# Will this change to a Trainium2 kernel pass its check?

The kernel runs 3 model parts in a row (w2v, aftf, olmo1) on the 8 cores of one Trainium2 chip. It is written with Tile and Bass and kept as a source tree under src/, which a build step joins into one file. The check builds it, runs it in the instruction-level simulator with the race detector on, and compares the outputs with a reference. The source before the change passes.

## The change

~~~diff
--- a/src/aftf/mix.py
+++ b/src/aftf/mix.py
@@ -24,12 +24,13 @@
     for r in range(4):
         step = nc.tensor.matmul(K.A.bank(bank)[:, 128 * r : 512], lhsT=src[:, r, :], rhs=K.A["nearT"][:, columns(r)], start=r == 0, stop=r == 3, skip_group_check=True)
     return s.pe.tick(step)
-def run(K):
+def run(K, loads=()):
     nc, a = K.nc, K.A
     vec, m = a["vec2"], a["negmax"]
     heT, hvT, sig, heN, hvN, rden = (a[n] for n in ("heT", "hvT", "sig", "heN", "hvN", "rden"))
     with section(K, "mix") as s:
         k, full = project(K, s, 0, "wk2", a["bkrow"][:, :])
+        K.stream.put(K, s, loads, full)
         s.dve.wait(full)
         top = s.dve.tick(nc.vector.tensor_reduce(out=m[:, 4:5], in_=k, axis=AX.X, op=ALU.max, negate=True))
         s.act.wait(top)
@@ -43,14 +44,13 @@
         gate = s.act.tick(nc.scalar.activation(out=sig[:, :], in_=q, func=ACTF.Sigmoid, bias=vec[:, BQ : BQ + 1], scale=1.0))
         hv = flip(K, s, a.half(0)[:, 0:512], hvT, hvN, both)
         s.dve.wait(weigh(K, s, 4, heN, he))
-        part = s.dve.tick(nc.vector.reciprocal(rden[:, :], a.bank(4)))
+        s.dve.wait(s.dve.tick(nc.vector.reciprocal(rden[:, :], a.bank(4))), gate)
+        part = s.dve.tick(nc.vector.tensor_tensor(out=rden[:, :], in0=rden[:, :], in1=sig[:, :], op=ALU.mult))
         s.dve.wait(weigh(K, s, 5, hvN, hv), part)
-        part = s.dve.tick(nc.vector.tensor_tensor(out=rden[:, :], in0=rden[:, :], in1=a.bank(5), op=ALU.mult))
-        s.dve.wait(part, gate)
         dst = a["mix2_s"][:, :, :].rearrange("p s (h i) -> p h s i", h=2)
         for h in range(2):
             two = lambda t: t[:, 256 * h : 256 * h + 256].rearrange("p (s i) -> p s i", i=32)
-            step = nc.vector.tensor_tensor(out=dst[:, h], in0=two(rden), in1=two(sig), op=ALU.mult)
+            step = nc.vector.tensor_tensor(out=dst[:, h], in0=two(rden), in1=two(a.bank(5)), op=ALU.mult)
         s.dve.tick(step)
         s.last(s.pe, a["x1_d"], a["wk2"], a["wv2"], a["wq2"], a["bkrow"], a["ones"], a["ident"], a["nearT"])
         s.last(s.dve, heT, hvT, sig, heN, hvN, rden, a["mix2_s"], vec, m, *a.pair[0:3])
--- a/src/common/exchange.py
+++ b/src/common/exchange.py
@@ -10,16 +10,19 @@
         K.round = (cc, iter(cc.sems))
         yield
         assert next(K.round[1], None) is None, "the round has transfers left"
-def send(K, dst, src, **how):
+def send(K, dst, src, later, **how):
     cc, sems = K.round
     arrived = next(sems)
     with K.nc.named_scope("send_" + src.tensor.name):
         inc = cc.remote_dma_broadcast_einops(dst, src, remote_sem=arrived, **how)
+        if later:
+            return lambda: cc.wait_inc(arrived, inc, acquire=[dst], block_collective=True)
         cc.wait_inc(arrived, inc, acquire=[dst])
-def gather(K, dst, src):
-    send(K, dst, src, repeat="R p c -> S p R c")
-def scatter(K, dst, src):
-    send(K, dst, src, rearrange="R p S c -> S p R c")
+def gather(K, dst, src, later=False):
+    flat = src if len(src.shape) == 2 else src.rearrange("p k t -> p (k t)")
+    return send(K, dst, flat, later, repeat="R p c -> S p R c")
+def scatter(K, dst, src, later=False):
+    return send(K, dst, src, later, rearrange="R p S c -> S p R c")
 def to_root(K, dst, parts):
     cc, sems = K.round
     arrived = next(sems)
--- a/src/common/mlp.py
+++ b/src/common/mlp.py
@@ -49,7 +49,7 @@
     with section(K, f"mlp_{p.hid}_{len(ups)}{len(downs)}") as s:
         banks = Banks(K, s)
         if beside:
-            beside.into(s)
+            beside.into(s, (4,))
         for other, steps in ((None, up(K, s, p, banks, ups)), (beside, down(K, s, p, banks, downs))):
             for _ in steps:
                 if banks.i == 1:
--- a/src/common/project.py
+++ b/src/common/project.py
@@ -1,6 +1,6 @@
 from src.common import norms
 from src.common.section import section
-from src.common.types import ALU
+from src.common.types import ACTF, ALU
 def matmuls(K, p):
     nc, a, T = K.nc, K.A, p.T
     mix, w = a[p.mix], a[p.w]
@@ -28,16 +28,23 @@
         s.last(s.pool, x, a[p.scratch], a["power"], a[p.after])
 def columns(K, p):
     nc, a, T = K.nc, K.A, p.T
-    z, h, vec, ps = a[p.z], a[p.h], a[p.vec], a.half(p.bank + 2)
+    z, h, vec = a[p.z], a[p.h], a[p.vec]
     with section(K, "columns_" + p.h) as s:
-        for k in range(8):
-            x = z[p.at : p.at + T, :].rearrange("p (f k) -> p f k", k=8)[:, :, k]
-            step = nc.tensor.transpose(ps[:, T * k : T * k + T], x, a["ident"][p.at : p.at + T, p.at : p.at + T])
-        s.dve.wait(s.pe.tick(step))
-        for k in range(8):
-            s1, s2 = vec[:, p.gain + k : p.gain + k + 1], vec[:, p.bias + k : p.bias + k + 1]
-            step = nc.vector.tensor_scalar(out=h[:, k, :], in0=ps[:, T * k : T * k + T], scalar1=s1, scalar2=s2, op0=ALU.mult, op1=ALU.add)
-        s.dve.tick(step)
+        for half, clock in enumerate((s.dve, s.act)):
+            ps = a.half(p.bank + 2 + half)
+            for k in range(4):
+                x = z[p.at : p.at + T, :].rearrange("p (f k) -> p f k", k=8)[:, :, 4 * half + k]
+                step = nc.tensor.transpose(ps[:, T * k : T * k + T], x, a["ident"][p.at : p.at + T, p.at : p.at + T])
+            clock.wait(s.pe.tick(step))
+            for k in range(4):
+                c = 4 * half + k
+                g, b = vec[:, p.gain + c : p.gain + c + 1], vec[:, p.bias + c : p.bias + c + 1]
+                out, in_ = h[:, c, :], ps[:, T * k : T * k + T]
+                if half:
+                    step = nc.scalar.activation(out=out, in_=in_, func=ACTF.Identity, bias=b, scale=g)
+                else:
+                    step = nc.vector.tensor_scalar(out=out, in0=in_, scalar1=g, scalar2=b, op0=ALU.mult, op1=ALU.add)
+            clock.tick(step)
+            s.last(clock, h, vec, a.pair[p.bank // 2 + 1])
         s.last(s.pe, z, a["ident"])
-        s.last(s.dve, h, vec, a.pair[p.bank // 2 + 1])
 
--- a/src/common/stream.py
+++ b/src/common/stream.py
@@ -1,5 +1,5 @@
 from src.common.section import section, whole
-RING = 4
+RING = 8
 class Stream:
     def __init__(self, tc):
         self.ring = [tc.alloc_semaphore(f"load{i}") for i in range(RING)]
--- a/src/olmo1/gateup.py
+++ b/src/olmo1/gateup.py
@@ -1,6 +1,6 @@
 from src.common.section import section
 from src.common.types import ACTF, ALU
-def quarter(K, q):
+def quarter(K, q, loads=()):
     nc, a = K.nc, K.A
     z, hid = a["z3_d"], a[f"hid3_s{q}"]
     names = (f"gate{q}", f"upw{q}")
@@ -12,6 +12,8 @@
                     lhsT = a[w][:, c // 8, c % 8, 128 * j : 128 * j + 128]
                     step = nc.tensor.matmul(ps[:, i, 0:256], lhsT=lhsT, rhs=z[:, :, 32 * c : 32 * c + 32], start=c == 0, stop=c == 15)
                 full = s.pe.tick(step)
+                if s.pe.n == 1:
+                    K.stream.put(K, s, loads, full)
                 if i == 0:
                     s.act.wait(full)
                     ready = s.act.tick(nc.scalar.activation(out=sg[:, :], in_=ps[:, 0, 0:256], func=ACTF.Silu))
--- a/src/olmo1/plan.py
+++ b/src/olmo1/plan.py
@@ -1,11 +1,11 @@
 from src.common.types import BF16, F32
 KB = 1024
-GATE_AT = (0, 46, 86, 70)
-DOWN_AT = (26, 34, 181, 143)
+GATE_AT = (0, 46, 86, 26)
+DOWN_AT = (70, 78, 181, 143)
 PLAN = {
-    **{f"gate{i}": (GATE_AT[i] * KB, (128, 2, 8, 256), BF16, (2, 2, 12, 13)[i], 16) for i in range(4)},
-    **{f"upw{i}": (GATE_AT[i] * KB + 8 * KB, (128, 2, 8, 256), BF16, (2, 2, 12, 13)[i], 16) for i in range(4)},
-    **{f"dn{i}": (DOWN_AT[i] * KB, (128, 8, 2, 256), BF16, (15, 15, 14, 14)[i], 17) for i in range(4)},
+    **{f"gate{i}": (GATE_AT[i] * KB, (128, 2, 8, 256), BF16, (2, 2, 12, 15)[i], 16) for i in range(4)},
+    **{f"upw{i}": (GATE_AT[i] * KB + 8 * KB, (128, 2, 8, 256), BF16, (2, 2, 12, 15)[i], 16) for i in range(4)},
+    **{f"dn{i}": (DOWN_AT[i] * KB, (128, 8, 2, 256), BF16, (13, 13, 14, 14)[i], 17) for i in range(4)},
     "z3_s": (67 * KB, (128, 16, 32), BF16, 15, 16),
     "z3_d": (135 * KB, (128, 8, 512), BF16, 11, 16),
     "sel": (44 * KB, (32, 224), BF16, 14, 17),
--- a/src/schedule.py
+++ b/src/schedule.py
@@ -25,21 +25,17 @@
     A, B, (C, D), P = GROUP["A"], GROUP["B"], aftf_groups.STRIPES, aftf_groups.PROJECT
     load_(K, "first", load.first(K))
     load.vectors(K)
-    load.biases(K)
-    load_(K, "heads", aftf_load.positions(K) + load.heads(K))
+    load_(K, "heads", load.heads(K) + aftf_load.positions(K) + load.kept(K))
     consts.make(K)
-    with exchange.round_of(K, 7, "h0_d0", "h0_d1", "mixA_d", "mixB_d", "hA_d", "pA_d0", "pA_d1"):
-        w2v_enter.run(K, 0)
+    with exchange.round_of(K, 6, "h0_1", "mixA_d", "mixB_d", "hA_d", "pA_d0", "pA_d1"):
         load.cast(K, 0, 16)
-        for b in range(2):
-            project.columns(K, w2v_enter.COLUMNS[b])
-            gather_rows(K, f"h0_d{b}", f"h0_s{b}")
-            if b == 0:
-                w2v_enter.run(K, 1)
+        w2v_enter.run(K)
+        gather(K, "h0_1", "h0_s")
+        load.biases(K)
         load.cast(K, 16, 39)
+        qkv.run(K, 0)
+        near.run(K)
         load.residual(K)
-        near.run(K)
-        qkv.run(K, 0)
         qkv.run(K, 1, load.second(K) + aftf_load.early(K))
         aftf_load.vectors(K)
         olmo1_load.vectors(K)
@@ -51,14 +47,14 @@
         project.matmuls(K, A)
         project.norm(K, A)
         project.columns(K, A)
-        gather_rows(K, "hA_d", "hA_s")
+        gather(K, "hA_d", "hA_s")
         attend.steps(K, both, 5)
         mlp.run(K, A, range(4), loads=olmo1_load.gate_up(K, 0) + olmo1_load.gate_up(K, 1))
         mlp.run(K, A, downs=range(4), beside=both)
+        scatter(K, "mixB_d", "mixB_s")
         scatter(K, "pA_d0", "pA_s0")
         mlp.run(K, A, downs=range(4, 8))
         scatter(K, "pA_d1", "pA_s1")
-        scatter(K, "mixB_d", "mixB_s")
         aftf_load.cast(K)
         olmo1_load.cast(K)
     with exchange.round_of(K, 5, "x1_d", "hB_d", "mix2_d", "h2_d0", "h2_d1"):
@@ -66,12 +62,12 @@
         enter.run(K, a["yA"])
         project.matmuls(K, B)
         project.columns(K, aftf_groups.ENTER)
-        gather_rows(K, "x1_d", "x1_s")
+        x1 = gather(K, "x1_d", "x1_s", later=True)
         project.norm(K, B)
         project.columns(K, B)
-        gather_rows(K, "hB_d", "hB_s")
-        load_(K, "aftf_late", aftf_load.late(K))
-        mix.run(K)
+        x1()
+        gather(K, "hB_d", "hB_s")
+        mix.run(K, aftf_load.late(K))
         scatter(K, "mix2_d", "mix2_s")
         mlp.run(K, B, range(3))
         project.matmuls(K, P)
@@ -79,10 +75,10 @@
         mlp.run(K, B, (3,))
         for p in (C, D):
             project.columns(K, p)
-            gather_rows(K, p.hd, p.h)
+            gather(K, p.hd, p.h)
         mlp.run(K, B, downs=(0, 1, 2, 3))
     with exchange.round_of(K, 8, "y0_root", "p2_0_d0", "p2_0_d1", "p2_1_d0", "p2_1_d1", "pB_d0", "pB_d1", "z3_d"):
-        mlp.run(K, C, range(4), range(4), loads=olmo1_load.gate_up(K, 3))
+        mlp.run(K, C, range(4), range(4), loads=olmo1_load.down(K, 0) + olmo1_load.down(K, 1))
         scatter(K, "p2_0_d0", "p2_0_s0")
         mlp.run(K, C, downs=range(4, 8))
         scatter(K, "p2_0_d1", "p2_0_s1")
@@ -91,25 +87,24 @@
         olmo1_enter.run(K, a["y2"])
         mlp.run(K, B, downs=(4, 5))
         olmo1_enter.columns(K)
-        exchange.gather(K, a["z3_d"][:, :, :], a["z3_s"][:, :, :].rearrange("p c t -> p (c t)"))
+        z3 = gather(K, "z3_d", "z3_s", later=True)
         mlp.run(K, B, downs=(6, 7))
-        scatter(K, "pB_d0", "pB_s0")
-        scatter(K, "pB_d1", "pB_s1")
-        mlp.run(K, D, downs=range(8), loads=olmo1_load.gate_up(K, 2))
-        scatter(K, "p2_1_d0", "p2_1_s0")
-        scatter(K, "p2_1_d1", "p2_1_s1")
+        mlp.run(K, D, downs=range(8))
+        z3()
+        for name in ("pB_{}0", "pB_{}1", "p2_1_{}0", "p2_1_{}1"):
+            scatter(K, name.format("d"), name.format("s"))
+        gateup.quarter(K, 0, olmo1_load.gate_up(K, 2) + olmo1_load.gate_up(K, 3))
         stores.send_stripes(K, a["y0_root"], w2v.A.stripes, a["yA"])
-        gateup.quarter(K, 0)
         finish.run(K, B)
         finish.run(K, D)
     with exchange.round_of(K, 9, "y0_root", "y1_root", "res3", "hid3_d0", "hid3_d1", "hid3_d2", "hid3_d3", "y2_root0", "y2_root1"):
         scatter(K, "res3", "y2c")
         down.selector(K)
-        load_(K, "olmo1_4", olmo1_load.down(K, 0) + olmo1_load.down(K, 1) + olmo1_load.down(K, 2) + olmo1_load.down(K, 3))
+        load_(K, "olmo1_4", olmo1_load.down(K, 2) + olmo1_load.down(K, 3))
         for q in range(4):
             if q:
                 gateup.quarter(K, q)
-            exchange.gather(K, a[f"hid3_d{q}"][:, :, :], a[f"hid3_s{q}"][:, :, :].rearrange("p j t -> p (j t)"))
+            gather(K, f"hid3_d{q}", f"hid3_s{q}")
             if q == 1:
                 stores.send_stripes(K, a["y0_root"], w2v.B.stripes, a["yB"])
                 stores.send_stripes(K, a["y1_root"], ((0, 1), (256, 1)), a["y2"])
@@ -120,8 +115,8 @@
             stores.send_columns(K, a[f"y2_root{i}"], a[f"y3_{i}"])
     for i in range(2):
         stores.store(K, 2, a[f"y2_root{i}"], 128 * i)
-def gather_rows(K, dst, src):
-    exchange.gather(K, K.A[dst][:, :, :], K.A[src][:, :, :].rearrange("p k t -> p (k t)"))
+def gather(K, dst, src, later=False):
+    return exchange.gather(K, K.A[dst][:, :, :], K.A[src][:, :, :], later)
 def scatter(K, dst, src):
     exchange.scatter(K, K.A[dst][:, :, :], K.A[src][:, :, :])
 
--- a/src/w2v/attend.py
+++ b/src/w2v/attend.py
@@ -15,19 +15,20 @@
         self.K, self.s, self.i = K, None, 0
         self.todo = [u for g in groups for b in range(2) for u in units(g, b)]
         self.exps, self.scaled, self.flipped, self.copied, self.mixed = [], [], [], [], []
-    def into(self, s):
-        self.s = s
-        return self
+    def into(self, s, flips):
+        self.s, self.flips = s, flips
     def ends(self, i):
         return 0 <= i < len(self.todo) and (i + 1 == len(self.todo) or self.todo[i + 1][:2] != self.todo[i][:2])
     def step(self):
         K, s, i, n = self.K, self.s, self.i, len(self.todo)
         if 0 <= i - 4 < n:
-            self.copied.append(copy(K, s, self.todo[i - 4], i - 4, self.flipped[i - 4]))
+            self.copied.append(copy(K, s, self.todo[i - 4], i - 4, *self.flipped[i - 4]))
         if i < n:
-            self.exps.append(weigh(K, s, self.todo[i], i, self.exps[-2:-1], self.flipped[i - 4 : i - 3]))
+            self.exps.append(weigh(K, s, self.todo[i], i, self.exps[-2:-1], [m for m, _ in self.flipped[i - 4 : i - 3]]))
         if 0 <= i - 3 < n:
-            self.flipped.append(flip(K, s, i - 3, self.scaled[i - 3], self.copied[-1:]))
+            n_free = len(self.flips) - 1
+            bank = self.flips[(i - 3) % len(self.flips)]
+            self.flipped.append(flip(K, s, i - 3, bank, self.scaled[i - 3], self.copied[-1 - n_free : -n_free or None]))
         if 0 <= i - 1 < n:
             self.scaled.append(scale(K, s, i - 1, self.exps[i - 1]))
         if self.ends(i - 4):
@@ -59,23 +60,23 @@
     s.dve.wait(s.dve.tick(nc.vector.reciprocal(st[:, 2:3], st[:, 1:2])))
     s.last(s.dve, p, att)
     return s.dve.tick(nc.vector.tensor_scalar(out=p[:, :], in0=p[:, :], scalar1=st[:, 2:3], scalar2=None, op0=ALU.mult))
-def flip(K, s, i, ready, bank_free):
-    nc, p, ps = K.nc, K.A[f"p{i % 4}"], K.A.half(4)
+def flip(K, s, i, bank, ready, bank_free):
+    nc, p, ps = K.nc, K.A[f"p{i % 4}"], K.A.half(bank)
     s.pe.wait(ready, *bank_free)
     for r in range(5):
         step = nc.tensor.transpose(ps[:, 128 * r : 128 * r + 128], p[:, 128 * r : 128 * r + 128], K.A["ident"][:, :])
-    s.last(s.pe, p, K.A["ident"], K.A.pair[2])
-    return s.pe.tick(step)
-def copy(K, s, unit, i, ready):
+    s.last(s.pe, p, K.A["ident"], K.A.pair[bank // 2])
+    return s.pe.tick(step), bank
+def copy(K, s, unit, i, ready, bank):
     nc, a = K.nc, K.A
     _, b, e, _, c = unit
-    cols = a.half(4)[:, 0:640].rearrange("p (r t) -> p r t", r=5)
+    cols = a.half(bank)[:, 0:640].rearrange("p (r t) -> p r t", r=5)
     clock, put = (s.dve, nc.vector.tensor_copy) if i % 4 == 3 else (s.act, nc.scalar.copy)
     clock.wait(ready)
     for e1 in (0, 1) if e is None else (e,):
         pT, n = a[f"pT{2 * b + e1}"], 64 if e is None else 128
         step = put(pT[:, :, c : c + n], cols[:, :, 64 * e1 : 64 * e1 + 64] if e is None else cols)
-        s.last(clock, pT, a.pair[2])
+        s.last(clock, pT, a.pair[bank // 2])
     return clock.tick(step)
 def mix(K, s, g, b, ready, bank_free):
     nc, a, n = K.nc, K.A, g.spans[b][1]
@@ -93,7 +94,7 @@
     return s.dve.tick(step)
 def steps(K, attend, n):
     with section(K, f"attend{attend.i}") as s:
-        attend.into(s)
+        attend.into(s, (4, 6))
         for _ in range(n):
             attend.step()
 
--- a/src/w2v/enter.py
+++ b/src/w2v/enter.py
@@ -1,16 +1,61 @@
-from types import SimpleNamespace
 from src.common import norms
 from src.common.section import section
-from src.w2v.config import EPS
+from src.common.types import ACTF, ALU
+from src.w2v.config import BLOCK, EPS
 from src.w2v.load import BA, GA
-COLUMNS = [SimpleNamespace(T=80, at=0, z=f"xe{b}", h=f"h0_s{b}", vec="vec1", gain=GA, bias=BA, bank=2 * b) for b in range(2)]
-def run(K, b):
+TILES, ROWS = 5, 80
+def run(K):
     nc, a = K.nc, K.A
-    x, sc = a[f"xe{b}"], a["st1"][0:80, b, :]
-    with section(K, f"enter_w2v{b}") as s:
-        ready = norms.mean_var(s, nc, sc, norms.stats(s, nc, x, sc))
-        s.dve.wait(norms.rstd(s, nc, sc, EPS, a["power"][0:80, 0:1], ready))
-        s.dve.tick(norms.normalize(nc, x[:, :], x[:, :], sc))
-        s.last(s.dve, x, a["st1"])
-        s.last(s.pool, a["power"])
+    with section(K, "enter_w2v") as s:
+        seen = [stats(K, s, t) for t in range(2)]
+        rows = norms.stats(s, nc, a["xe1"], a["st1"][0:ROWS, TILES, :])
+        z = [normalize(K, s, t, seen[t]) for t in range(2)]
+        seen.append(stats(K, s, 2))
+        row_columns(K, s, rows, lambda: seen.append(stats(K, s, 3)))
+        seen.append(stats(K, s, 4))
+        z += [normalize(K, s, t, seen[t]) for t in range(2, TILES)]
+        flip(K, s, z)
+        s.last(s.pe, a["ident"], a["xe1"], *(a[f"xt{t}"] for t in range(TILES)))
+        s.last(s.pool, a["st1"], a["power"])
+        for e in (s.act, s.dve):
+            s.last(e, a["h0_0"], a["h0_s"], a["vec1"], a["st1"], a.pair[0], a.pair[1])
+def stats(K, s, t):
+    return norms.stats(s, K.nc, K.A[f"xt{t}"], K.A["st1"][:, t, :])
+def normalize(K, s, t, ready):
+    nc, x, sc = K.nc, K.A[f"xt{t}"][:, :], K.A["st1"][:, t, :]
+    ready = norms.rstd(s, nc, sc, EPS, K.A["power"][:, 0:1], norms.mean_var(s, nc, sc, ready))
+    s.act.wait(norms.shift(s, nc, sc, ready))
+    return s.act.tick(nc.scalar.activation(out=x, in_=x, func=ACTF.Identity, bias=sc[:, 14:15], scale=sc[:, 1:2]))
+def empty(K, s, clock, out, in_, k, full):
+    nc, vec = K.nc, K.A["vec1"]
+    g, b = vec[:, GA + k : GA + k + 1], vec[:, BA + k : BA + k + 1]
+    clock.wait(full)
+    if clock is s.act:
+        return s.act.tick(nc.scalar.activation(out=out, in_=in_, func=ACTF.Identity, bias=b, scale=g))
+    return s.dve.tick(nc.vector.tensor_scalar(out=out, in0=in_, scalar1=g, scalar2=b, op0=ALU.mult, op1=ALU.add))
+def row_columns(K, s, ready, between):
+    nc, a, sc = K.nc, K.A, K.A["st1"][0:ROWS, TILES, :]
+    x = a["xe1"]
+    ready = norms.rstd(s, nc, sc, EPS, a["power"][0:ROWS, 0:1], norms.mean_var(s, nc, sc, ready))
+    s.dve.wait(ready)
+    s.pe.wait(s.dve.tick(norms.normalize(nc, x[:, :], x[:, :], sc)))
+    between()
+    for half, clock in enumerate((s.act, s.dve)):
+        ps = a.half(2 + half)
+        for k in range(4):
+            c = x[:, :].rearrange("p (f k) -> p f k", k=8)[:, :, 4 * half + k]
+            step = nc.tensor.transpose(ps[:, ROWS * k : ROWS * k + ROWS], c, a["ident"][0:ROWS, 0:ROWS])
+        full = s.pe.tick(step)
+        for k in range(4):
+            empty(K, s, clock, a["h0_s"][:, 4 * half + k, :], ps[:, ROWS * k : ROWS * k + ROWS], 4 * half + k, full)
+def flip(K, s, z):
+    nc, a, emptied = K.nc, K.A, []
+    s.pe.wait(*z)
+    for k in range(8):
+        ps = a.half(k % 2)[:, 0:BLOCK]
+        s.pe.wait(*emptied[k - 2 : k - 1])
+        for t in range(TILES):
+            x = a[f"xt{t}"][:, :].rearrange("p (f k) -> p f k", k=8)[:, :, k]
+            step = nc.tensor.transpose(ps[:, 128 * t : 128 * t + 128], x, a["ident"][:, :])
+        emptied.append(empty(K, s, (s.act, s.dve)[k % 2], a["h0_0"][:, k, :], ps, k, s.pe.tick(step)))
 
--- a/src/w2v/load.py
+++ b/src/w2v/load.py
@@ -4,15 +4,16 @@
 from src.w2v.config import A, B, rows
 GA, BA, BQ, BK, BV, GM, BM, BUP = 0, 8, 16, 17, 18, 19, 27, 35
 def first(K):
-    x, out = K.ins["w2v_x"], []
-    for b in range(2):
-        t = K.A[f"xe{b}"]
-        out.append((t, t[0:64, :], x[bass.ds(K.rank * 64 + 640 * b, 64), :]))
-        out.append((t, t[64:80, :], x[bass.ds(K.rank * 16 + 640 * b + 512, 16), :]))
+    x, xe, xt = K.ins["w2v_x"], K.A["xe1"], [K.A[f"xt{t}"] for t in range(5)]
+    tiles = [(xt[t], xt[t][:, :], x[128 * t : 128 * t + 128, :]) for t in range(5)]
+    rest = [(xe, xe[0:64, :], x[bass.ds(K.rank * 64 + 640, 64), :]), (xe, xe[64:80, :], x[bass.ds(K.rank * 16 + 1152, 16), :])]
+    return tiles[:2] + rest + tiles[2:]
+def kept(K):
+    out = []
     for g in (A, B):
         t = K.A[f"x{g.name}b"]
         for h, (start, step) in enumerate(g.stripes):
-            out.append((t, t[32 * h : 32 * h + 32, :], rows(x, start, step, K.rank * 32, 32)))
+            out.append((t, t[32 * h : 32 * h + 32, :], rows(K.ins["w2v_x"], start, step, K.rank * 32, 32)))
     return out
 def heads(K):
     return [folded(K, f"w{n}1", "w2v_w_" + n) for n in "vkq"]
--- a/src/w2v/plan.py
+++ b/src/w2v/plan.py
@@ -1,9 +1,11 @@
 from src.common.types import BF16, F32
 KB = 1024
 PLAN = {
-    **{f"xe{b}": ((46 + 2 * b) * KB, (80, 1024), BF16, 0, 0) for b in range(2)},
-    **{f"h0_s{b}": (50 * KB + 1280 * b, (128, 8, 80), BF16, 0, 1) for b in range(2)},
-    **{f"h0_d{b}": (10 * KB * b, (128, 8, 640), BF16, 0, 1) for b in range(2)},
+    **{f"xt{t}": ((46 + 2 * t) * KB, (128, 1024), BF16, 0, 0) for t in range(5)},
+    "xe1": (56 * KB, (80, 1024), BF16, 0, 0),
+    "h0_s": (58 * KB, (128, 8, 80), BF16, 0, 1),
+    "h0_0": (0, (128, 8, 640), BF16, 0, 1),
+    "h0_1": (10 * KB, (128, 8, 640), BF16, 0, 1),
     "wq1": (121 * KB, (128, 8, 128), BF16, 0, 1),
     "wk1": (123 * KB, (128, 8, 128), BF16, 0, 1),
     "wv1": (125 * KB, (128, 8, 128), BF16, 0, 1),
@@ -44,7 +46,7 @@
     "vec1": (197 * KB, (128, 40), F32, 0, 13),
     "bo1": (66 * KB, (96, 1024), BF16, 0, 1),
     "bd1": (68 * KB, (96, 1024), BF16, 0, 13),
-    "st1": (62 * KB + 512, (128, 2, 16), F32, 0, 1),
+    "st1": (62 * KB + 512, (128, 6, 16), F32, 0, 1),
     "stg1": (197 * KB + 768, (128, 2, 16), F32, 4, 13),
     "att1": (63 * KB, (128, 20, 4), F32, 2, 6),
     "zg": (64 * KB, (96, 1024), BF16, 4, 7),
--- a/src/w2v/qkv.py
+++ b/src/w2v/qkv.py
@@ -2,30 +2,33 @@
 from src.common.types import ACTF, ALU
 from src.w2v.config import BLOCK
 from src.w2v.load import BK, BQ, BV
-def parts(h, k):
+def parts(K, b, k):
+    h = K.A[f"h0_{b}"]
+    if b == 0:
+        return h[:, k, 0:512], h[:, k, 512:640]
     return h[:, :, 80 * k : 80 * k + 64], h[:, :, 80 * k + 64 : 80 * k + 80]
 def run(K, b, loads=()):
     nc, a = K.nc, K.A
-    h, vec, kT, v = a[f"h0_d{b}"], a["vec1"], a["kT"], a["v"]
+    vec, kT, v = a["vec1"], a["kT"], a["v"]
     with section(K, f"qkv{b}") as s:
-        vT = biased(K, s, a["vT"], 0, a.pair[0], BV, s.pe.tick(columns(K, a.pair[0], "wv1", h)))
+        vT = biased(K, s, a["vT"], 0, a.pair[0], BV, s.pe.tick(columns(K, a.pair[0], "wv1", b)))
         K.stream.put(K, s, loads, vT)
-        biased(K, s, kT, BLOCK * b, a.pair[1], BK, s.pe.tick(columns(K, a.pair[1], "wk1", h)))
-        queries(K, s, b, s.pe.tick(columns(K, a.pair[2], "wq1", h)))
+        biased(K, s, kT, BLOCK * b, a.pair[1], BK, s.pe.tick(columns(K, a.pair[1], "wk1", b)))
+        queries(K, s, b, s.pe.tick(columns(K, a.pair[2], "wq1", b)))
         s.pe.wait(vT)
         ps = a.half(6)[:, 0:640]
         for t in range(5):
             step = nc.tensor.transpose(ps[:, 128 * t : 128 * t + 128], a["vT"][:, 128 * t : 128 * t + 128], a["ident"][:, :])
         s.act.wait(s.pe.tick(step))
         s.act.tick(nc.scalar.copy(v[:, 5 * b : 5 * b + 5, :], ps.rearrange("p (t f) -> p t f", t=5)))
-        s.last(s.pe, h, a["wk1"], a["wq1"], a["wv1"], a["vT"], a["ident"])
+        s.last(s.pe, a[f"h0_{b}"], a["wk1"], a["wq1"], a["wv1"], a["vT"], a["ident"])
         s.last(s.act, kT, v, vec, a.pair[0], a.pair[1], a.pair[3])
         s.last(s.dve, a["qA"], a["qB"], vec, a.pair[2])
-def columns(K, ps, w, h):
+def columns(K, ps, w, b):
     nc, a = K.nc, K.A
     for half, n in ((0, 512), (1, 128)):
         for k in range(8):
-            step = nc.tensor.matmul(ps[:, half, 0:n], lhsT=a[w][:, k, :], rhs=parts(h, k)[half], start=k == 0, stop=k == 7)
+            step = nc.tensor.matmul(ps[:, half, 0:n], lhsT=a[w][:, k, :], rhs=parts(K, b, k)[half], start=k == 0, stop=k == 7)
     return step
 def biased(K, s, out, c0, ps, bias, full):
     s.act.wait(full)
~~~

## Review

The diff lets Attend.step rotate the flip bank over self.flips: (4, 6) in steps and (4,) beside mlp. The list flipped now holds pairs, and copied slices depend on n_free. The question from that hunk: in the source before the change, which banks and tiles do weigh, flip and copy use, and which waits guard them?

~~~text
$ cat -n src/w2v/attend.py | sed -n '1,80p'
1	from src.common.section import section
2	from src.common.types import ACTF, ALU, AX
3	from src.w2v.config import BLOCK
4	def units(g, b):
5	    q0, n = g.spans[b]
6	    return [(g, b, e, q0 + 128 * i, 128 * i) for i in range(n // 128) for e in range(2)] + [(g, b, None, q0 + n - 64, n - 64)]
7	def pieces(g, b):
8	    q, end = g.spans[b][0], sum(g.spans[b])
9	    while q < end:
10	        stop = min(end, (q // 256 + 1) * 256)
11	        yield q - g.spans[b][0], q // 256, q % 256 // 32, (stop - q) // 32
12	        q = stop
13	class Attend:
14	    def __init__(self, K, groups):
15	        self.K, self.s, self.i = K, None, 0
16	        self.todo = [u for g in groups for b in range(2) for u in units(g, b)]
17	        self.exps, self.scaled, self.flipped, self.copied, self.mixed = [], [], [], [], []
18	    def into(self, s):
19	        self.s = s
20	        return self
21	    def ends(self, i):
22	        return 0 <= i < len(self.todo) and (i + 1 == len(self.todo) or self.todo[i + 1][:2] != self.todo[i][:2])
23	    def step(self):
24	        K, s, i, n = self.K, self.s, self.i, len(self.todo)
25	        if 0 <= i - 4 < n:
26	            self.copied.append(copy(K, s, self.todo[i - 4], i - 4, self.flipped[i - 4]))
27	        if i < n:
28	            self.exps.append(weigh(K, s, self.todo[i], i, self.exps[-2:-1], self.flipped[i - 4 : i - 3]))
29	        if 0 <= i - 3 < n:
30	            self.flipped.append(flip(K, s, i - 3, self.scaled[i - 3], self.copied[-1:]))
31	        if 0 <= i - 1 < n:
32	            self.scaled.append(scale(K, s, i - 1, self.exps[i - 1]))
33	        if self.ends(i - 4):
34	            self.mixed.append(mix(K, s, *self.todo[i - 4][:2], self.copied[-2:], self.mixed[-1:]))
35	        self.i += 1
36	def weigh(K, s, unit, i, pair_free, p_free):
37	    nc, a = K.nc, K.A
38	    g, b, e, q0, _ = unit
39	    q, kT, pair, p, att = a["q" + g.name], a["kT"], a.pair[i % 2], a[f"p{i % 4}"], a["att1"]
40	    st = att[:, i, :]
41	    s.pe.wait(*pair_free)
42	    for half in range(2):
43	        c = BLOCK * b + 320 * half
44	        for e1 in (0, 1) if e is None else (e,):
45	            rows = slice(64 * e1, 64 * e1 + 64)
46	            out, cols = (pair[rows, half, 0:320], slice(q0, q0 + 64)) if e is None else (pair[:, half, 0:320], slice(q0, q0 + 128))
47	            step = nc.tensor.matmul(out, lhsT=q[rows, cols], rhs=kT[rows, c : c + 320], start=True, stop=True)
48	    s.dve.wait(s.pe.tick(step))
49	    top = s.dve.tick(nc.vector.tensor_reduce(out=st[:, 0:1], in_=pair[:, :, 0:320], axis=AX.XY, op=ALU.max, negate=True))
50	    s.act.wait(top, *p_free)
51	    out = p[:, :].rearrange("p (h c) -> p h c", h=2)
52	    s.last(s.pe, q, kT)
53	    s.last(s.act, pair, att, p)
54	    return s.act.tick(nc.scalar.activation(out=out, in_=pair[:, :, 0:320], func=ACTF.Exp, bias=st[:, 0:1], scale=1.0, accum_out=st[:, 1:2]))
55	def scale(K, s, i, ready):
56	    nc, p, att = K.nc, K.A[f"p{i % 4}"], K.A["att1"]
57	    st = att[:, i, :]
58	    s.dve.wait(ready)
59	    s.dve.wait(s.dve.tick(nc.vector.reciprocal(st[:, 2:3], st[:, 1:2])))
60	    s.last(s.dve, p, att)
61	    return s.dve.tick(nc.vector.tensor_scalar(out=p[:, :], in0=p[:, :], scalar1=st[:, 2:3], scalar2=None, op0=ALU.mult))
62	def flip(K, s, i, ready, bank_free):
63	    nc, p, ps = K.nc, K.A[f"p{i % 4}"], K.A.half(4)
64	    s.pe.wait(ready, *bank_free)
65	    for r in range(5):
66	        step = nc.tensor.transpose(ps[:, 128 * r : 128 * r + 128], p[:, 128 * r : 128 * r + 128], K.A["ident"][:, :])
67	    s.last(s.pe, p, K.A["ident"], K.A.pair[2])
68	    return s.pe.tick(step)
69	def copy(K, s, unit, i, ready):
70	    nc, a = K.nc, K.A
71	    _, b, e, _, c = unit
72	    cols = a.half(4)[:, 0:640].rearrange("p (r t) -> p r t", r=5)
73	    clock, put = (s.dve, nc.vector.tensor_copy) if i % 4 == 3 else (s.act, nc.scalar.copy)
74	    clock.wait(ready)
75	    for e1 in (0, 1) if e is None else (e,):
76	        pT, n = a[f"pT{2 * b + e1}"], 64 if e is None else 128
77	        step = put(pT[:, :, c : c + n], cols[:, :, 64 * e1 : 64 * e1 + 64] if e is None else cols)
78	        s.last(clock, pT, a.pair[2])
79	    return clock.tick(step)
80	def mix(K, s, g, b, ready, bank_free):
~~~

The lines answer: flip and copy use half(4) and pair[2]; weigh alternates pair[i % 2]; flip waits copied[-1:]. The lines after 80, which hold the body of mix, were not shown. Hazards opened here: bank 6 may be another reader's; a flip under the two-bank rule after a one-bank flip waits only on the copy two back. The question: which bank does mix use, and how does steps end?

~~~text
$ cat -n src/w2v/attend.py | sed -n '80,102p'
80	def mix(K, s, g, b, ready, bank_free):
81	    nc, a, n = K.nc, K.A, g.spans[b][1]
82	    out, mixed = a.bank(5)[:, 0:n], a[f"mix{g.name}_s"]
83	    s.pe.wait(*ready, *bank_free)
84	    for r in range(5):
85	        for e in range(2):
86	            rows, pT = slice(64 * e, 64 * e + 64), a[f"pT{2 * b + e}"]
87	            step = nc.tensor.matmul(out[rows, :], lhsT=a["v"][:, 5 * b + r, rows], rhs=pT[:, r, 0:n], start=r == 0, stop=r == 4)
88	            s.last(s.pe, pT, a["v"])
89	    s.dve.wait(s.pe.tick(step))
90	    for c, h, s0, ns in pieces(g, b):
91	        step = nc.vector.tensor_copy(mixed[:, s0 : s0 + ns, 32 * h : 32 * h + 32], out[:, c : c + 32 * ns].rearrange("p (s i) -> p s i", i=32))
92	    s.last(s.dve, mixed, a.pair[2])
93	    return s.dve.tick(step)
94	def steps(K, attend, n):
95	    with section(K, f"attend{attend.i}") as s:
96	        attend.into(s)
97	        for _ in range(n):
98	            attend.step()
~~~

The first read showed flip and copy on half(4), the second mix on bank(5). The diff hunk in src/common/mlp.py calls beside.into(s, (4,)) in a section that also runs up and down matmuls through Banks. The question: which PSUM banks does Banks hand out there, when does a banked step meet a step of Attend, and what do the up and down loops wait on?

~~~text
$ cat -n src/common/mlp.py | sed -n '1,75p'
1	from src.common.section import section
2	from src.common.types import ACTF
3	def chunks(T):
4	    n = 8 if 8 * T <= 512 else 4
5	    return [(r, n) for r in range(0, 8, n)]
6	class Banks:
7	    def __init__(self, K, s):
8	        self.K, self.s, self.i, self.emptied = K, s, 0, []
9	    def take(self, n):
10	        self.s.pe.wait(*self.emptied[-2:-1] if self.i > 1 else ())
11	        self.i += 1
12	        return self.K.A.bank(6 + (self.i - 1) % 2)[:, 0:n]
13	    def give(self, mark):
14	        self.emptied.append(mark)
15	        return mark
16	def up(K, s, p, banks, tiles):
17	    nc, a, T = K.nc, K.A, p.T
18	    h, w, hid = a[p.hd], a[p.wup], a[p.hid]
19	    for j in tiles:
20	        for r0, nr in chunks(T):
21	            ps = banks.take(nr * T)
22	            for k in range(8):
23	                cols = h[:, r0 : r0 + nr, T * k : T * k + T]
24	                mm = nc.tensor.matmul(ps, lhsT=w[:, k, 128 * j : 128 * j + 128], rhs=cols, start=k == 0, stop=k == 7)
25	            s.act.wait(s.pe.tick(mm))
26	            b, out = a[p.vec][:, p.bup + j : p.bup + j + 1], hid[:, j, r0 * T : r0 * T + nr * T]
27	            s.last(s.pe, h, w)
28	            s.last(s.act, hid, a[p.vec], a.pair[3])
29	            banks.give(s.act.tick(nc.scalar.activation(out=out, in_=ps, func=ACTF.Gelu_apprx_tanh, bias=b)))
30	            yield
31	def down(K, s, p, banks, tiles):
32	    nc, a, T = K.nc, K.A, p.T
33	    w, hid = a[p.wdn], a[p.hid]
34	    s.pe.wait(*banks.emptied[-1:])
35	    for j in tiles:
36	        for r0, nr in chunks(T):
37	            ps = banks.take(nr * T)
38	            for k in range(4):
39	                mm = nc.tensor.matmul(ps, lhsT=w[:, k, 128 * j : 128 * j + 128], rhs=hid[:, k, r0 * T : r0 * T + nr * T], start=k == 0, stop=k == 3)
40	            e, copy = ((s.dve, nc.vector.tensor_copy), (s.act, nc.scalar.copy))[banks.i % 2]
41	            e.wait(s.pe.tick(mm))
42	            out = a[f"{p.ps}{j // 4}"]
43	            s.last(s.pe, w, hid)
44	            s.last(e, out, a.pair[3])
45	            banks.give(e.tick(copy(out[:, r0 : r0 + nr, T * (j % 4) : T * (j % 4) + T], ps.rearrange("p (s t) -> p s t", t=T))))
46	            yield
47	def run(K, p, ups=(), downs=(), beside=None, loads=()):
48	    a = K.A
49	    with section(K, f"mlp_{p.hid}_{len(ups)}{len(downs)}") as s:
50	        banks = Banks(K, s)
51	        if beside:
52	            beside.into(s)
53	        for other, steps in ((None, up(K, s, p, banks, ups)), (beside, down(K, s, p, banks, downs))):
54	            for _ in steps:
55	                if banks.i == 1:
56	                    K.stream.put(K, s, loads, (s.pe, 1))
57	                if other:
58	                    other.step()
~~~

Answers: mix writes bank(5) and pair[2]; Banks.take hands out banks 6 and 7, the first two without a wait. Flip i-3 is copied one step later, perhaps in a later section, so a flip left in bank 6 at the end of steps could be overwritten by mlp. Following the schedule hunk of the diff: how many steps run before each mlp section?

~~~text
$ cat -n src/schedule.py | sed -n '1,80p'
1	from src.aftf import enter, mix, near
2	from src.aftf import groups as aftf_groups
3	from src.aftf import load as aftf_load
4	from src.aftf import plan as aftf_plan
5	from src.common import arena, consts, exchange, finish, mlp, project, stores
6	from src.common.context import Kernel
7	from src.olmo1 import down, gateup
8	from src.olmo1 import enter as olmo1_enter
9	from src.olmo1 import load as olmo1_load
10	from src.olmo1 import plan as olmo1_plan
11	from src.w2v import attend, load, qkv
12	from src.w2v import enter as w2v_enter
13	from src.w2v import config as w2v
14	from src.w2v import plan as w2v_plan
15	from src.w2v.groups import GROUP
16	PLAN = {**consts.PLAN, **w2v_plan.PLAN, **aftf_plan.PLAN, **olmo1_plan.PLAN}
17	def run(tc, ins, outs):
18	    nc = tc.nc
19	    with nc.sbuf_tensor("arena", [128, arena.SIZE // 4], arena.F32) as slab:
20	        K = Kernel(tc, ins, outs, arena.Arena(nc, slab, PLAN))
21	        with tc.manual_schedule():
22	            stages(K)
23	def stages(K):
24	    a, load_ = K.A, K.stream.issue
25	    A, B, (C, D), P = GROUP["A"], GROUP["B"], aftf_groups.STRIPES, aftf_groups.PROJECT
26	    load_(K, "first", load.first(K))
27	    load.vectors(K)
28	    load.biases(K)
29	    load_(K, "heads", aftf_load.positions(K) + load.heads(K))
30	    consts.make(K)
31	    with exchange.round_of(K, 7, "h0_d0", "h0_d1", "mixA_d", "mixB_d", "hA_d", "pA_d0", "pA_d1"):
32	        w2v_enter.run(K, 0)
33	        load.cast(K, 0, 16)
34	        for b in range(2):
35	            project.columns(K, w2v_enter.COLUMNS[b])
36	            gather_rows(K, f"h0_d{b}", f"h0_s{b}")
37	            if b == 0:
38	                w2v_enter.run(K, 1)
39	        load.cast(K, 16, 39)
40	        load.residual(K)
41	        near.run(K)
42	        qkv.run(K, 0)
43	        qkv.run(K, 1, load.second(K) + aftf_load.early(K))
44	        aftf_load.vectors(K)
45	        olmo1_load.vectors(K)
46	        aftf_load.biases(K)
47	        both = attend.Attend(K, (w2v.A, w2v.B))
48	        attend.steps(K, both, 12)
49	        scatter(K, "mixA_d", "mixA_s")
50	        attend.steps(K, both, 4)
51	        project.matmuls(K, A)
52	        project.norm(K, A)
53	        project.columns(K, A)
54	        gather_rows(K, "hA_d", "hA_s")
55	        attend.steps(K, both, 5)
56	        mlp.run(K, A, range(4), loads=olmo1_load.gate_up(K, 0) + olmo1_load.gate_up(K, 1))
57	        mlp.run(K, A, downs=range(4), beside=both)
58	        scatter(K, "pA_d0", "pA_s0")
59	        mlp.run(K, A, downs=range(4, 8))
60	        scatter(K, "pA_d1", "pA_s1")
61	        scatter(K, "mixB_d", "mixB_s")
62	        aftf_load.cast(K)
63	        olmo1_load.cast(K)
64	    with exchange.round_of(K, 5, "x1_d", "hB_d", "mix2_d", "h2_d0", "h2_d1"):
65	        finish.run(K, A)
66	        enter.run(K, a["yA"])
67	        project.matmuls(K, B)
68	        project.columns(K, aftf_groups.ENTER)
69	        gather_rows(K, "x1_d", "x1_s")
70	        project.norm(K, B)
71	        project.columns(K, B)
72	        gather_rows(K, "hB_d", "hB_s")
73	        load_(K, "aftf_late", aftf_load.late(K))
74	        mix.run(K)
75	        scatter(K, "mix2_d", "mix2_s")
76	        mlp.run(K, B, range(3))
77	        project.matmuls(K, P)
78	        project.norm(K, P)
79	        mlp.run(K, B, (3,))
80	        for p in (C, D):
~~~

Answer: steps runs 12, 4 and 5 times, then mlp A ups runs before the mlp with beside=both. By the hunk, step i=20 flips unit 17, and 17 % 2 picks bank 6; its copy falls to step 21, after ups. That holds if both.todo has over 17 units. Do the spans in src/w2v, which the printed attend.py reads as g.spans, give that many?

~~~text
$ grep -rnE 'spans|BLOCK|^A\b|^B\b|A, B =|att1|bank=|Namespace\(' src/w2v
src/w2v/config.py:4:BLOCK, BLOCKS, TOKENS = 640, 2, 1280
src/w2v/config.py:10:    spans: tuple
src/w2v/config.py:17:A = Group("A", ((1, 2), (513, 2)), ((0, 320), (320, 192)))
src/w2v/config.py:18:B = Group("B", ((0, 2), (512, 2), (1024, 1)), ((0, 320), (320, 448)))
src/w2v/groups.py:6:    return SimpleNamespace(
src/w2v/groups.py:8:        after="bd1", bank=bank, hd=f"h{n}_d", wup="wup1", hid="hid" + n, bup=BUP, wdn="wdn1", ps=f"p{n}_s", pd=f"p{n}_d", y="y" + n, at=0,
src/w2v/plan.py:49:    "att1": (63 * KB, (128, 20, 4), F32, 2, 6),
src/w2v/enter.py:6:COLUMNS = [SimpleNamespace(T=80, at=0, z=f"xe{b}", h=f"h0_s{b}", vec="vec1", gain=GA, bias=BA, bank=2 * b) for b in range(2)]
src/w2v/attend.py:3:from src.w2v.config import BLOCK
src/w2v/attend.py:5:    q0, n = g.spans[b]
src/w2v/attend.py:8:    q, end = g.spans[b][0], sum(g.spans[b])
src/w2v/attend.py:11:        yield q - g.spans[b][0], q // 256, q % 256 // 32, (stop - q) // 32
src/w2v/attend.py:39:    q, kT, pair, p, att = a["q" + g.name], a["kT"], a.pair[i % 2], a[f"p{i % 4}"], a["att1"]
src/w2v/attend.py:43:        c = BLOCK * b + 320 * half
src/w2v/attend.py:56:    nc, p, att = K.nc, K.A[f"p{i % 4}"], K.A["att1"]
src/w2v/attend.py:81:    nc, a, n = K.nc, K.A, g.spans[b][1]
src/w2v/qkv.py:3:from src.w2v.config import BLOCK
src/w2v/qkv.py:13:        biased(K, s, kT, BLOCK * b, a.pair[1], BK, s.pe.tick(columns(K, a.pair[1], "wk1", h)))
~~~

Answer: spans (320, 192) and (320, 448) give 5 + 3 + 5 + 7 = 20 units by units(), so unit 17 is flipped at step 20 into half(6) and copied at step 21. What half(6) reads after ups has written bank(6) depends on how these names map. Do half, bank and pair, used throughout the diff, share PSUM bytes?

~~~text
$ grep -rnE 'def (half|bank|pair)|self\.pair|psum|half\(|bitcast|\.view\(' src
src/olmo1/enter.py:16:    z, z3, vec, ps = a["zg2"], a["z3_s"], a["vec3"], a.half(2)
src/common/arena.py:22:        self.pair = [nc.alloc_psum_tensor(f"pair{i}", [128, 2, 512], F32) for i in range(PAIRS)]
src/common/arena.py:25:    def bank(self, i):
src/common/arena.py:26:        return self.pair[i // 2][:, i % 2, :]
src/common/arena.py:27:    def half(self, i):
src/common/arena.py:28:        return self.pair[i // 2][:, i % 2, :].bitcast(BF16)
src/common/project.py:31:    z, h, vec, ps = a[p.z], a[p.h], a[p.vec], a.half(p.bank + 2)
src/aftf/mix.py:40:        he = flip(K, s, a.half(3)[:, 0:512], heT, heN, heavy)
src/aftf/mix.py:44:        hv = flip(K, s, a.half(0)[:, 0:512], hvT, hvN, both)
src/aftf/near.py:19:            ps = a.half(4 + r % 2)
src/w2v/attend.py:63:    nc, p, ps = K.nc, K.A[f"p{i % 4}"], K.A.half(4)
src/w2v/attend.py:72:    cols = a.half(4)[:, 0:640].rearrange("p (r t) -> p r t", r=5)
src/w2v/qkv.py:16:        ps = a.half(6)[:, 0:640]
~~~

Answer: half(i) is bank(i) bitcast to BF16, in the same pair tensor. So copy 17 reads F32 sums of down as BF16 pairs, with no foreign tensor named; the low halves likely hold NaN patterns. Open: columns, later gathers, RING, plan moves. Which value checks, named NaN or finite, does the simulator described under docs apply?

~~~text
$ grep -rnE '[Nn]a[Nn]|finite|uninit|unwritten|stale' docs
(library or docs, not printed)
~~~

Answer: whether the simulator stops on NaN stays open. The outcome of bad values in copy 17, which attend.py moves into pT, turns on the library. Does the code under lib/concourse raise on NaN in an instruction's input or output?

~~~text
$ grep -rnE 'isnan|isfinite|require_finite|require_nnan|check_nan|nan_check|[Uu]ninitiali[sz]ed' lib/concourse
(library or docs, not printed)
~~~

Answer: lib/concourse/timeline_sim.py:173-174 defaults require_finite and require_nnan to True, so a NaN made by copy 17 likely stops the run. An earlier fault could come first: the diff adds xt0 to xt4 at 46 to 56 KB and h0_s at 58 KB. Who else lies there in src/w2v/plan.py?

~~~text
$ cat -n src/w2v/plan.py | sed -n '1,62p'
1	from src.common.types import BF16, F32
2	KB = 1024
3	PLAN = {
4	    **{f"xe{b}": ((46 + 2 * b) * KB, (80, 1024), BF16, 0, 0) for b in range(2)},
5	    **{f"h0_s{b}": (50 * KB + 1280 * b, (128, 8, 80), BF16, 0, 1) for b in range(2)},
6	    **{f"h0_d{b}": (10 * KB * b, (128, 8, 640), BF16, 0, 1) for b in range(2)},
7	    "wq1": (121 * KB, (128, 8, 128), BF16, 0, 1),
8	    "wk1": (123 * KB, (128, 8, 128), BF16, 0, 1),
9	    "wv1": (125 * KB, (128, 8, 128), BF16, 0, 1),
10	    "vT": (190 * KB, (128, 640), BF16, 1, 1),
11	    "qA": (135 * KB, (128, 512), BF16, 1, 6),
12	    "qB": (136 * KB, (128, 768), BF16, 1, 6),
13	    "kT": (137 * KB + 512, (128, 1280), BF16, 1, 6),
14	    "v": (140 * KB, (128, 10, 128), BF16, 1, 6),
15	    "p0": (142 * KB + 512, (128, 640), BF16, 2, 6),
16	    "p1": (142 * KB + 1792, (128, 640), BF16, 2, 6),
17	    "p2": (142 * KB + 3072, (128, 640), BF16, 2, 6),
18	    "p3": (142 * KB + 4352, (128, 640), BF16, 2, 6),
19	    **{f"pT{i}": ((181 * KB, 147 * KB + 512)[i // 2] + 4480 * (i % 2), (128, 5, 448), BF16, 2, 6) for i in range(4)},
20	    "wo1": (70 * KB, (128, 8, 1024), BF16, 0, 7),
21	    "wup1": (86 * KB, (128, 8, 512), BF16, 0, 9),
22	    "wdn1": (94 * KB, (128, 4, 1024), BF16, 0, 11),
23	    "xA": (102 * KB, (64, 1024), F32, 0, 8),
24	    "xB": (106 * KB, (96, 1024), F32, 0, 13),
25	    "xAb": (110 * KB, (64, 1024), BF16, 0, 1),
26	    "xBb": (112 * KB, (96, 1024), BF16, 0, 1),
27	    "mixA_s": (114 * KB, (128, 8, 64), BF16, 2, 4),
28	    "mixA_d": (115 * KB, (128, 8, 64), BF16, 0, 4),
29	    "mixB_s": (116 * KB, (128, 8, 96), BF16, 3, 7),
30	    "mixB_d": (117 * KB + 512, (128, 8, 96), BF16, 0, 7),
31	    "hA_s": (121 * KB, (128, 8, 64), BF16, 4, 6),
32	    "hB_s": (122 * KB, (128, 8, 96), BF16, 7, 9),
33	    "hA_d": (127 * KB, (128, 8, 512), BF16, 0, 6),
34	    "hB_d": (143 * KB, (128, 8, 768), BF16, 7, 9),
35	    "hidA": (159 * KB, (128, 4, 512), BF16, 6, 6),
36	    "hidB": (159 * KB, (128, 4, 768), BF16, 9, 11),
37	    **{f"pA_s{h}": (165 * KB + 4096 * h, (128, 8, 256), BF16, 6, 8) for h in range(2)},
38	    **{f"pA_d{h}": (173 * KB + 4096 * h, (128, 8, 256), BF16, 0, 8) for h in range(2)},
39	    **{f"pB_s{h}": (181 * KB + 6144 * h, (128, 8, 384), BF16, 11, 13) for h in range(2)},
40	    **{f"pB_d{h}": (143 * KB + 6144 * h, (128, 8, 384), BF16, 11, 13) for h in range(2)},
41	    "yA": (193 * KB, (64, 1024), BF16, 8, 10),
42	    "yB": (195 * KB, (96, 1024), BF16, 13, 14),
43	    "vec1_b": (199 * KB, (128, 40), BF16, 0, 1),
44	    "vec1": (197 * KB, (128, 40), F32, 0, 13),
45	    "bo1": (66 * KB, (96, 1024), BF16, 0, 1),
46	    "bd1": (68 * KB, (96, 1024), BF16, 0, 13),
47	    "st1": (62 * KB + 512, (128, 2, 16), F32, 0, 1),
48	    "stg1": (197 * KB + 768, (128, 2, 16), F32, 4, 13),
49	    "att1": (63 * KB, (128, 20, 4), F32, 2, 6),
50	    "zg": (64 * KB, (96, 1024), BF16, 4, 7),
51	}
~~~

Answer: the printed plan puts only xe0, xe1, h0_s0 and h0_s1 in 46 to 60 KB, and the diff drops, replaces or moves these; other plans were not shown. copy 17 fills pT2, printed at 147 KB + 512. Its bank-6 conflict rests on sections not draining Attend. By the with section line in attend.py, what do s.last, tick and the section end in src/common wait for?

~~~text
$ grep -rnE . src/common/section.py
1:from contextlib import contextmanager
2:ENGINES = ("tensor", "scalar", "vector", "gpsimd")
3:def whole(t):
4:    return t[tuple(slice(None) for _ in t.shape)]
5:class Clock:
6:    def __init__(self, section, engine, sem):
7:        self.section, self.engine, self.sem, self.n, self.seen = section, engine, sem, 0, {}
8:    def tick(self, step):
9:        step.then_inc(self.sem, 1)
10:        self.n += 1
11:        return self, self.n
12:    def wait(self, *marks):
13:        for clock, n in marks:
14:            if clock.section is self.section and self.seen.get(clock, 0) < n:
15:                self.seen[clock] = n
16:                self.engine.wait_ge(clock.sem, n)
17:class Section:
18:    def __init__(self, nc, sems, done):
19:        self.done, self.at_end, self.loads = done, {}, {}
20:        self.sp = Clock(self, nc.sync, None)
21:        self.clocks = [Clock(self, getattr(nc, e), sem) for e, sem in zip(ENGINES, sems)]
22:        self.pe, self.act, self.dve, self.pool = self.clocks
23:    def free(self, mark, *tensors):
24:        self.done.setdefault((mark[0].sem, mark[1]), []).extend(map(whole, tensors))
25:    def last(self, clock, *tensors):
26:        for t in tensors:
27:            self.at_end[clock, t.name] = t
28:    def close(self):
29:        for (clock, _), t in self.at_end.items():
30:            self.free((clock, clock.n), t)
31:        for c in self.clocks:
32:            if c.n:
33:                self.done.setdefault((c.sem, c.n), [])
34:@contextmanager
35:def section(K, name):
36:    done = {}
37:    with K.nc.named_scope(name), K.tc.tile_critical(name=name, done=done):
38:        s = Section(K.nc, K.sems, done)
39:        yield s
40:        s.close()
~~~

Answer: section.py lines 13-16 skip marks of another section; lines 28-33 only record done marks, so no section end brings copy 17 forward. Still open: RING 8 and K.stream.put called from more sections, which could block earlier. By the stream.py hunk of the diff, how does the ring reuse a semaphore and what does put count on?

~~~text
$ cat -n src/common/stream.py | sed -n '1,50p'
1	from src.common.section import section, whole
2	RING = 4
3	class Stream:
4	    def __init__(self, tc):
5	        self.ring = [tc.alloc_semaphore(f"load{i}") for i in range(RING)]
6	        self.turn = 0
7	    def put(self, K, s, loads, *marks):
8	        s.sp.wait(*marks)
9	        for tensor, dst, src in loads:
10	            sem = self.ring[self.turn % RING]
11	            n = s.loads.get(sem.num, 0)
12	            if self.turn >= RING:
13	                K.nc.sync.wait_ge(sem, n)
14	            s.loads[sem.num] = n + 16
15	            K.nc.sync.dma_start(out=dst, in_=src).then_inc(sem, 16)
16	            s.done.setdefault((sem, n + 16), []).append(whole(tensor))
17	            self.turn += 1
18	    def issue(self, K, name, loads):
19	        with section(K, "load_" + name) as s:
20	            self.put(K, s, loads)
21	def folded(K, name, src, k=8):
22	    t = K.A[name]
23	    return t, whole(t), K.ins[src][:, :].rearrange("(p k) n -> p k n", k=k)
24	def blocked(K, name, src):
25	    t = K.A[name]
26	    return t, whole(t), K.ins[src][:, :].rearrange("(k p) n -> p k n", p=128)
~~~

Independent of the stream lines: the exchange.py hunk of the diff defers cc.wait_inc for x1_d and z3_d, with hB_d sent after x1() and the pB scatters after z3(). The old send called cc.wait_inc right after the broadcast. The question: how does round_of in src/common/exchange.py allot semaphores, so that a deferred wait keeps its own arrival count?

~~~text
$ cat -n src/common/exchange.py | sed -n '1,45p'
1	from contextlib import contextmanager
2	from concourse import mybir
3	from concourse.replica_groups import get_cc_xor_peer_info
4	from src.common.section import whole
5	from src.common.types import CORES, GROUPS
6	@contextmanager
7	def round_of(K, transfers, *filled):
8	    outs = [whole(K.A[n]) for n in filled]
9	    with K.tc.collective(replica_groups=GROUPS, shared_outs=outs, sems=transfers) as cc:
10	        K.round = (cc, iter(cc.sems))
11	        yield
12	        assert next(K.round[1], None) is None, "the round has transfers left"
13	def send(K, dst, src, **how):
14	    cc, sems = K.round
15	    arrived = next(sems)
16	    with K.nc.named_scope("send_" + src.tensor.name):
17	        inc = cc.remote_dma_broadcast_einops(dst, src, remote_sem=arrived, **how)
18	        cc.wait_inc(arrived, inc, acquire=[dst])
19	def gather(K, dst, src):
20	    send(K, dst, src, repeat="R p c -> S p R c")
21	def scatter(K, dst, src):
22	    send(K, dst, src, rearrange="R p S c -> S p R c")
23	def to_root(K, dst, parts):
24	    cc, sems = K.round
25	    arrived = next(sems)
26	    for place, src in parts(0):
27	        K.nc.gpsimd.dma_start(out=place, in_=src)
28	    for arm in K.tc.SwitchCoreId([mybir.EngineType.Pool], n=128):
29	        rank = arm.logical % CORES
30	        if rank:
31	            peer = get_cc_xor_peer_info(arm.logical, rank)
32	            for place, src in parts(rank):
33	                cc.remote_dma(place, src, remote_sem=arrived, pid=peer.peer_pid, routing_id=peer.peer_routing_id, dma_engine_mask=peer.peer_dma_mask)
34	        else:
35	            masks = [get_cc_xor_peer_info(arm.logical + r, r).peer_dma_mask for r in range(1, CORES)]
36	            cc.wait_entry_barrier(synchronizes=[whole(dst)])
37	            cc.wait_inc(arrived, len(parts(0)) * sum(m.bit_count() for m in masks), acquire=[whole(dst)])
~~~

Answers: put, in stream.py lines 7-17, counts per semaphore and section; exchange.py lines 13-18 take a fresh semaphore per transfer, so a deferred wait keeps its count. RING 8, the outer memory plans, the columns bank and olmo1 loads stay open. The question now: does the overwritten bank 6 end the run, and as NaN or as wrong values?

## Verdict

1. The change rotates flips in steps over banks 4 and 6, and passes (4,) beside mlp. Before, flip and copy used half(4) (attend.py 63, 72), which Banks never hands out: mlp.py line 12 gives bank(6) and bank(7).
2. config.py 17-18 gives 5 + 3 + 5 + 7 = 20 units. schedule.py runs 12 + 4 + 5 = 21 steps (i = 0 to 20). The last one flips unit 20 - 3 = 17; 17 % 2 = 1 picks bank 6. Its copy belongs to step 21.
3. schedule.py 56 runs mlp A ups first, on banks 6 and 7. Line 57 then writes down's first result to bank 6 (mlp.py 37-46) before step 21. Banks.take waits for nothing on its first two banks, and section.py 28-33 brings no copy forward. arena.py 25-28 makes half(6) the same bytes as bank(6).
4. Copy 17 is on scalar (17 % 4 = 1), behind down's own scalar copy. Flip 18 waits for copy 17 before the third take. Thus no race is likely, only lost data.
5. Copy 17 reads F32 sums as BF16. Their low halves are arbitrary bits, so some have an all-ones exponent; require_finite defaults to True in timeline_sim.py 173. NaN is likelier than merely wrong values.
6. Exchange semaphores are one per transfer (exchange.py 15), so deferral keeps counts. Still open and weighed lower: RING 8, columns' second bank, the olmo1 moves and other plans' tiles at 46 to 60 KB.

Forecast: NaN or inf.

## The check

~~~text
tile_stack_w2v_aftf_olmo1.py: 35 modules, 1114 lines
E   concourse.bass_interp.WorkerFailure: Worker process crashed during simulation: 1 (exit code 1), 2 (exit code 1), 3 (exit code 1), 4 (exit code 1), 5 (exit code 1), 6 (exit code 1), 7 (exit code 1), 8 (exit code 1)
E   Worker 1 raised bass_rust.NonfiniteError: pair3 has 150 nan elements, 0.18310546875%
E   caused by RuntimeError: in instruction I-1294: OpDebugInfo(OpDebugInfoData { op_name: None, tensorizer_id: None, filename: Some("tile_stack_w2v_aftf_olmo1.py"), lineno: Some(791), bass_funcname: Some("w2v_attend__copy"), kernel_name: Some("test_tile_stack_w2v_aftf_olmo1:timed_kernel/mlp_hidA_04"), 
E   (The other workers' errors are in this exception's `raised`, and on stderr.)
1 failed
~~~

## Finding the cause

The run named pair3 with 150 nan elements in copy, section mlp_hidA_04, as the lines on flip 17 foretold. A steps count of 6 would leave unit 18 in bank 4 instead. To test this with the columns change, which bank do the groups in src pass to project, where unit 12 stays pending after 16 steps?

~~~text
$ grep -rnE 'bank=|bank\b.*=|group\(|GROUP =|attend\.steps|beside|p\.bank' src
src/schedule.py:44:        attend.steps(K, both, 12)
src/schedule.py:46:        attend.steps(K, both, 4)
src/schedule.py:51:        attend.steps(K, both, 5)
src/schedule.py:53:        mlp.run(K, A, downs=range(4), beside=both)
src/common/mlp.py:47:def run(K, p, ups=(), downs=(), beside=None, loads=()):
src/common/mlp.py:51:        if beside:
src/common/mlp.py:52:            beside.into(s, (4,))
src/common/mlp.py:53:        for other, steps in ((None, up(K, s, p, banks, ups)), (beside, down(K, s, p, banks, downs))):
src/common/project.py:11:                mm = nc.tensor.matmul(a.bank(p.bank + half)[0:T, :], lhsT=mix[:, r, :], rhs=w[:, r, cols], start=r == 0, stop=r == 7)
src/common/project.py:13:        s.last(s.pe, mix, w, a.pair[p.bank // 2])
src/common/project.py:19:            ps, cols = a.bank(p.bank + half), slice(512 * half, 512 * half + 512)
src/common/project.py:27:        s.last(s.dve, z, a.pair[p.bank // 2])
src/common/project.py:34:            ps = a.half(p.bank + 2 + half)
src/common/project.py:48:            s.last(clock, h, vec, a.pair[p.bank // 2 + 1])
src/common/finish.py:8:            ps, cols = a.bank(p.bank + half), slice(512 * half, 512 * half + 512)
src/common/finish.py:16:        s.last(s.dve, x, y, a.pair[p.bank // 2])
src/aftf/mix.py:5:def project(K, s, bank, w, bias_row=None):
src/aftf/mix.py:25:        step = nc.tensor.matmul(K.A.bank(bank)[:, 128 * r : 512], lhsT=src[:, r, :], rhs=K.A["nearT"][:, columns(r)], start=r == 0, stop=r == 3, skip_group_check=True)
src/aftf/mix.py:53:            step = nc.vector.tensor_tensor(out=dst[:, h], in0=two(rden), in1=two(a.bank(5)), op=ALU.mult)
src/aftf/groups.py:3:ENTER = SimpleNamespace(T=MINE, at=0, z="zg2", h="x1_s", vec="vec2", gain=GA, bias=BA, bank=0)
src/aftf/groups.py:4:PROJECT = SimpleNamespace(T=MINE, mix="mix2_d", w="wo2", x="xC", z="zg2", scratch="stg2", row=1, eps=EPS, after="bd2", bank=0)
src/aftf/groups.py:7:        T=32, at=32 * h, z="zg2", h=f"h2_s{h}", vec="vec2", gain=GM, bias=BM, bank=2 * h, hd=f"h2_d{h}", wup="wup2", hid=f"hid2_{h}", bup=BUP,
src/w2v/groups.py:8:        after="bd1", bank=bank, hd=f"h{n}_d", wup="wup1", hid="hid" + n, bup=BUP, wdn="wdn1", ps=f"p{n}_s", pd=f"p{n}_d", y="y" + n, at=0,
src/w2v/groups.py:10:GROUP = {"A": names(A, 0), "B": names(B, 0)}
src/w2v/attend.py:30:            bank = self.flips[(i - 3) % len(self.flips)]
src/w2v/attend.py:73:    cols = a.half(bank)[:, 0:640].rearrange("p (r t) -> p r t", r=5)
src/w2v/qkv.py:46:        src = ps[:, bank, c0 : c0 + n] if by == 1 else ps[:, bank, 0 : 2 * n].rearrange("p (n two) -> p n two", two=2)[:, :, c0]
~~~

Answer: src/w2v/groups.py line 10 gives bank 0 to both groups, so project for A stays in banks 0 to 3 and unit 12 in bank 4 is safe. The question for this run: once six steps leave unit 18 pending in bank 4, does the kernel pass, or does another fault follow?

The message names 150 nan elements in pair3, read by w2v_attend copy in section mlp_hidA_04. The 12 + 4 + 5 steps of schedule.py lines 44, 46 and 51 end at i = 20, where flip writes unit 17 to bank 6, since 17 % 2 = 1 in (4, 6). Its copy waits until step 21, beside down. In between, mlp A ups, and then the first take of down, overwrite bank 6 (mlp.py line 12 hands out 6 and 7), so copy reads F32 bits as BF16. The change of attend.into(s, (4, 6)) in steps set this off. With six steps, unit 17 is copied before ups and unit 18 stays pending in bank 4; down still has four steps, i = 22 to 25, for copies 18 and 19 and the last mix.

~~~diff
--- a/src/schedule.py
+++ b/src/schedule.py
@@ -48,7 +48,7 @@
         project.norm(K, A)
         project.columns(K, A)
         gather(K, "hA_d", "hA_s")
-        attend.steps(K, both, 5)
+        attend.steps(K, both, 6)
         mlp.run(K, A, range(4), loads=olmo1_load.gate_up(K, 0) + olmo1_load.gate_up(K, 1))
         mlp.run(K, A, downs=range(4), beside=both)
         scatter(K, "mixB_d", "mixB_s")
~~~

The nan in pair3 should vanish, because copy 17 then runs in the attend section before ups and unit 18 waits in bank 4, which Banks does not hand out. The kernel likely passes; the columns, stream and memory changes that were not fully read could still hold a further fault.

~~~text
tile_stack_w2v_aftf_olmo1.py: 35 modules, 1114 lines
E   concourse.bass_interp.WorkerFailure: Worker process crashed during simulation: 1 (exit code 1), 2 (exit code 1), 3 (exit code 1), 4 (exit code 1), 6 (exit code 1), 7 (exit code 1), 8 (exit code 1)
E   Worker 1 raised RuntimeError: Attempt to read data for sbuf tensor timed_kernel/yA_148 (id: 61) accessed memory that's potentially conflicting with
E     - timed_kernel/sg0_225 (debug: Some(OpDebugInfo(OpDebugInfoData { op_name: None, tensorizer_id: None, filename: Some("tile_stack_w2v_aftf_olmo1.py"), lineno: Some(385), bass_funcname: Some("common_arena__Arena.__init__"), kernel_name: Some("test_tile_stack_w2v_aftf_olmo1:timed_kernel"), 
E     - timed_kernel/sg1_226 (debug: Some(OpDebugInfo(OpDebugInfoData { op_name: None, tensorizer_id: None, filename: Some("tile_stack_w2v_aftf_olmo1.py"), lineno: Some(385), bass_funcname: Some("common_arena__Arena.__init__"), kernel_name: Some("test_tile_stack_w2v_aftf_olmo1:timed_kernel"), 
E    [len(self.mem_ids) = 144]
E   caused by RuntimeError: in instruction I-2458: OpDebugInfo(OpDebugInfoData { op_name: None, tensorizer_id: None, filename: Some("tile_stack_w2v_aftf_olmo1.py"), lineno: Some(441), bass_funcname: Some("common_exchange__to_root"), kernel_name: Some("test_tile_stack_w2v_aftf_olmo1:timed_kernel"), 
E   (The other workers' errors are in this exception's `raised`, and on stderr.)
1 failed
~~~

The nan is gone; a second fault came. to_root reads yA where sg0 and sg1 lie. The plan printed yA at 193 KB, and the diff moves gateup.quarter(K, 0) ahead of stores.send_stripes for yA. The question: where do src/olmo1/plan.py and the others place sg0 and sg1, and who uses them in gateup?

~~~text
$ grep -rnE 'sg\{|"sg|"yA"|yA|\(1(8[5-9]|9[0-9]) \* KB|f"sg' src
src/olmo1/gateup.py:9:            ps, sg = a.pair[(2 * q + j) % 4], a[f"sg{j}"]
src/olmo1/plan.py:16:    "sg0": (193 * KB, (128, 256), F32, 16, 16),
src/olmo1/plan.py:17:    "sg1": (194 * KB, (128, 256), F32, 16, 16),
src/olmo1/plan.py:20:    "vec3": (197 * KB + 320, (128, 16), F32, 0, 15),
src/olmo1/plan.py:21:    "vec3_b": (197 * KB + 384, (128, 16), BF16, 0, 5),
src/schedule.py:62:        enter.run(K, a["yA"])
src/schedule.py:97:        stores.send_stripes(K, a["y0_root"], w2v.A.stripes, a["yA"])
src/aftf/plan.py:30:    "bo2": (199 * KB, (64, 1024), BF16, 5, 8),
src/aftf/plan.py:32:    "vec2": (197 * KB + 160, (128, 40), F32, 0, 15),
src/aftf/plan.py:33:    "vec2_b": (198 * KB, (128, 40), BF16, 0, 7),
src/aftf/plan.py:34:    "stg2": (197 * KB + 512, (128, 3, 16), F32, 4, 15),
src/aftf/plan.py:35:    "negmax": (198 * KB + 512, (128, 8), F32, 0, 10),
src/aftf/plan.py:36:    "bkrow": (198 * KB + 128, (1, 128), BF16, 0, 10),
src/w2v/plan.py:12:    "vT": (190 * KB, (128, 640), BF16, 1, 1),
src/w2v/plan.py:43:    "yA": (193 * KB, (64, 1024), BF16, 8, 10),
src/w2v/plan.py:44:    "yB": (195 * KB, (96, 1024), BF16, 13, 14),
src/w2v/plan.py:45:    "vec1_b": (199 * KB, (128, 40), BF16, 0, 1),
src/w2v/plan.py:46:    "vec1": (197 * KB, (128, 40), F32, 0, 13),
src/w2v/plan.py:50:    "stg1": (197 * KB + 768, (128, 2, 16), F32, 4, 13),
~~~

Answer: sg0 lies at 193 KB and sg1 at 194 KB, 128 x 256 F32 each, 1 KB per partition, over yA at 193 KB, 2 KB. The old order sent yA before quarter 0. The question: is a free 2 KB printed in the changed src/olmo1/plan.py?

~~~text
$ cat -n src/olmo1/plan.py | sed -n '1,45p'
1	from src.common.types import BF16, F32
2	KB = 1024
3	GATE_AT = (0, 46, 86, 26)
4	DOWN_AT = (70, 78, 181, 143)
5	PLAN = {
6	    **{f"gate{i}": (GATE_AT[i] * KB, (128, 2, 8, 256), BF16, (2, 2, 12, 15)[i], 16) for i in range(4)},
7	    **{f"upw{i}": (GATE_AT[i] * KB + 8 * KB, (128, 2, 8, 256), BF16, (2, 2, 12, 15)[i], 16) for i in range(4)},
8	    **{f"dn{i}": (DOWN_AT[i] * KB, (128, 8, 2, 256), BF16, (13, 13, 14, 14)[i], 17) for i in range(4)},
9	    "z3_s": (67 * KB, (128, 16, 32), BF16, 15, 16),
10	    "z3_d": (135 * KB, (128, 8, 512), BF16, 11, 16),
11	    "sel": (44 * KB, (32, 224), BF16, 14, 17),
12	    "sel_f": (45 * KB, (32, 224), F32, 14, 14),
13	    "res3": (20 * KB, (32, 8, 256), BF16, 16, 17),
14	    **{f"hid3_s{q}": ((62 + q) * KB, (128, 2, 256), BF16, 16, 17) for q in range(4)},
15	    **{f"hid3_d{q}": ((102 + 8 * q) * KB, (128, 8, 512), BF16, 16, 17) for q in range(4)},
16	    "sg0": (193 * KB, (128, 256), F32, 16, 16),
17	    "sg1": (194 * KB, (128, 256), F32, 16, 16),
18	    **{f"y3_{i}": (66 * KB + 512 * i, (128, 256), BF16, 17, 17) for i in range(2)},
19	    "y2c": (16 * KB, (32, 8, 256), BF16, 15, 17),
20	    "vec3": (197 * KB + 320, (128, 16), F32, 0, 15),
21	    "vec3_b": (197 * KB + 384, (128, 16), BF16, 0, 5),
22	}
~~~

Independent of the olmo1 plan lines: the failing order lies in the last part of the changed schedule, which the diff shows only in part. The question: what stands between quarter 0, the y0_root transfer, the two finish runs and the next round?

~~~text
$ cat -n src/schedule.py | sed -n '74,121p'
74	        project.norm(K, P)
75	        mlp.run(K, B, (3,))
76	        for p in (C, D):
77	            project.columns(K, p)
78	            gather(K, p.hd, p.h)
79	        mlp.run(K, B, downs=(0, 1, 2, 3))
80	    with exchange.round_of(K, 8, "y0_root", "p2_0_d0", "p2_0_d1", "p2_1_d0", "p2_1_d1", "pB_d0", "pB_d1", "z3_d"):
81	        mlp.run(K, C, range(4), range(4), loads=olmo1_load.down(K, 0) + olmo1_load.down(K, 1))
82	        scatter(K, "p2_0_d0", "p2_0_s0")
83	        mlp.run(K, C, downs=range(4, 8))
84	        scatter(K, "p2_0_d1", "p2_0_s1")
85	        mlp.run(K, D, range(4))
86	        finish.run(K, C)
87	        olmo1_enter.run(K, a["y2"])
88	        mlp.run(K, B, downs=(4, 5))
89	        olmo1_enter.columns(K)
90	        z3 = gather(K, "z3_d", "z3_s", later=True)
91	        mlp.run(K, B, downs=(6, 7))
92	        mlp.run(K, D, downs=range(8))
93	        z3()
94	        for name in ("pB_{}0", "pB_{}1", "p2_1_{}0", "p2_1_{}1"):
95	            scatter(K, name.format("d"), name.format("s"))
96	        gateup.quarter(K, 0, olmo1_load.gate_up(K, 2) + olmo1_load.gate_up(K, 3))
97	        stores.send_stripes(K, a["y0_root"], w2v.A.stripes, a["yA"])
98	        finish.run(K, B)
99	        finish.run(K, D)
100	    with exchange.round_of(K, 9, "y0_root", "y1_root", "res3", "hid3_d0", "hid3_d1", "hid3_d2", "hid3_d3", "y2_root0", "y2_root1"):
101	        scatter(K, "res3", "y2c")
102	        down.selector(K)
103	        load_(K, "olmo1_4", olmo1_load.down(K, 2) + olmo1_load.down(K, 3))
104	        for q in range(4):
105	            if q:
106	                gateup.quarter(K, q)
107	            gather(K, f"hid3_d{q}", f"hid3_s{q}")
108	            if q == 1:
109	                stores.send_stripes(K, a["y0_root"], w2v.B.stripes, a["yB"])
110	                stores.send_stripes(K, a["y1_root"], ((0, 1), (256, 1)), a["y2"])
111	        stores.store(K, 0, a["y0_root"])
112	        stores.store(K, 1, a["y1_root"])
113	        for i in range(2):
114	            down.run(K, i)
115	            stores.send_columns(K, a[f"y2_root{i}"], a[f"y3_{i}"])
116	    for i in range(2):
117	        stores.store(K, 2, a[f"y2_root{i}"], 128 * i)
118	def gather(K, dst, src, later=False):
119	    return exchange.gather(K, K.A[dst][:, :, :], K.A[src][:, :, :], later)
120	def scatter(K, dst, src):
121	    exchange.scatter(K, K.A[dst][:, :, :], K.A[src][:, :, :])
~~~

Independent of the schedule lines: the aftf tiles share the arena with the moved olmo1 loads and with sg0 and sg1. The question: which tiles in src/aftf/plan.py lie at 26 to 42 KB and 70 to 102 KB, where gate3, dn0, dn1 and gate2 are loaded, and until which stage do their lines say they live?

~~~text
$ cat -n src/aftf/plan.py | sed -n '1,50p'
1	from src.common.types import BF16, F32
2	KB = 1024
3	PLAN = {
4	    "pos": (42 * KB, (128, 4, 512), BF16, 0, 9),
5	    "nearT": (156 * KB + 256, (128, 1280), BF16, 0, 10),
6	    "wq2": (22 * KB, (128, 8, 128), BF16, 0, 10),
7	    "wk2": (24 * KB, (128, 8, 128), BF16, 0, 10),
8	    "wv2": (20 * KB, (128, 8, 128), BF16, 0, 10),
9	    "wup2": (26 * KB, (128, 8, 512), BF16, 0, 14),
10	    "wdn2": (34 * KB, (128, 4, 1024), BF16, 0, 14),
11	    "wo2": (70 * KB, (128, 8, 1024), BF16, 8, 12),
12	    "x1_s": (123 * KB + 512, (128, 8, 64), BF16, 8, 10),
13	    "x1_d": (135 * KB, (128, 8, 512), BF16, 7, 10),
14	    "heT": (62 * KB, (128, 512), BF16, 10, 10),
15	    "hvT": (63 * KB, (128, 512), BF16, 10, 10),
16	    "sig": (64 * KB, (128, 512), BF16, 10, 10),
17	    "heN": (65 * KB, (128, 4, 128), BF16, 10, 10),
18	    "hvN": (66 * KB, (128, 4, 128), BF16, 10, 10),
19	    "rden": (114 * KB, (128, 512), F32, 10, 10),
20	    "mix2_s": (119 * KB, (128, 8, 64), BF16, 10, 12),
21	    "mix2_d": (120 * KB, (128, 8, 64), BF16, 10, 12),
22	    "xC": (110 * KB, (64, 1024), F32, 8, 15),
23	    "zg2": (205 * KB, (64, 1024), BF16, 8, 15),
24	    **{f"h2_s{h}": (124 * KB + 512 + 512 * h, (128, 8, 32), BF16, 12, 14) for h in range(2)},
25	    **{f"h2_d{h}": ((127 + 4 * h) * KB, (128, 8, 256), BF16, 10, 14) for h in range(2)},
26	    **{f"hid2_{h}": ((155 + 2 * h) * KB, (128, 4, 256), BF16, 14, 14) for h in range(2)},
27	    **{f"p2_{h}_s{j}": ((165 + 4 * h + 2 * j) * KB, (128, 8, 128), BF16, 14, 15) for h in range(2) for j in range(2)},
28	    **{f"p2_{h}_d{j}": ((173 + 4 * h + 2 * j) * KB, (128, 8, 128), BF16, 10, 15) for h in range(2) for j in range(2)},
29	    "y2": (42 * KB, (64, 1024), BF16, 15, 17),
30	    "bo2": (199 * KB, (64, 1024), BF16, 5, 8),
31	    "bd2": (201 * KB, (64, 1024), BF16, 5, 15),
32	    "vec2": (197 * KB + 160, (128, 40), F32, 0, 15),
33	    "vec2_b": (198 * KB, (128, 40), BF16, 0, 7),
34	    "stg2": (197 * KB + 512, (128, 3, 16), F32, 4, 15),
35	    "negmax": (198 * KB + 512, (128, 8), F32, 0, 10),
36	    "bkrow": (198 * KB + 128, (1, 128), BF16, 0, 10),
37	}
~~~

Answer: sg0 and sg1 at 193 and 194 KB meet yA, which line 97 reads after line 96. In these plans res3 ends at 24 KB (20 KB + 8 x 256 x 2 bytes), gate3 starts at 26 KB, and wk2 at 24 KB is live until stage 10. Is another tile, from consts or stores, placed in 24 to 26 KB?

~~~text
$ grep -rnE 'KB|_root\{?|\(24 |SIZE =|PLAN = ' src
src/olmo1/plan.py:2:KB = 1024
src/olmo1/plan.py:5:PLAN = {
src/olmo1/plan.py:6:    **{f"gate{i}": (GATE_AT[i] * KB, (128, 2, 8, 256), BF16, (2, 2, 12, 15)[i], 16) for i in range(4)},
src/olmo1/plan.py:7:    **{f"upw{i}": (GATE_AT[i] * KB + 8 * KB, (128, 2, 8, 256), BF16, (2, 2, 12, 15)[i], 16) for i in range(4)},
src/olmo1/plan.py:8:    **{f"dn{i}": (DOWN_AT[i] * KB, (128, 8, 2, 256), BF16, (13, 13, 14, 14)[i], 17) for i in range(4)},
src/olmo1/plan.py:9:    "z3_s": (67 * KB, (128, 16, 32), BF16, 15, 16),
src/olmo1/plan.py:10:    "z3_d": (135 * KB, (128, 8, 512), BF16, 11, 16),
src/olmo1/plan.py:11:    "sel": (44 * KB, (32, 224), BF16, 14, 17),
src/olmo1/plan.py:12:    "sel_f": (45 * KB, (32, 224), F32, 14, 14),
src/olmo1/plan.py:13:    "res3": (20 * KB, (32, 8, 256), BF16, 16, 17),
src/olmo1/plan.py:14:    **{f"hid3_s{q}": ((62 + q) * KB, (128, 2, 256), BF16, 16, 17) for q in range(4)},
src/olmo1/plan.py:15:    **{f"hid3_d{q}": ((102 + 8 * q) * KB, (128, 8, 512), BF16, 16, 17) for q in range(4)},
src/olmo1/plan.py:16:    "sg0": (193 * KB, (128, 256), F32, 16, 16),
src/olmo1/plan.py:17:    "sg1": (194 * KB, (128, 256), F32, 16, 16),
src/olmo1/plan.py:18:    **{f"y3_{i}": (66 * KB + 512 * i, (128, 256), BF16, 17, 17) for i in range(2)},
src/olmo1/plan.py:19:    "y2c": (16 * KB, (32, 8, 256), BF16, 15, 17),
src/olmo1/plan.py:20:    "vec3": (197 * KB + 320, (128, 16), F32, 0, 15),
src/olmo1/plan.py:21:    "vec3_b": (197 * KB + 384, (128, 16), BF16, 0, 5),
src/schedule.py:16:PLAN = {**consts.PLAN, **w2v_plan.PLAN, **aftf_plan.PLAN, **olmo1_plan.PLAN}
src/schedule.py:80:    with exchange.round_of(K, 8, "y0_root", "p2_0_d0", "p2_0_d1", "p2_1_d0", "p2_1_d1", "pB_d0", "pB_d1", "z3_d"):
src/schedule.py:97:        stores.send_stripes(K, a["y0_root"], w2v.A.stripes, a["yA"])
src/schedule.py:100:    with exchange.round_of(K, 9, "y0_root", "y1_root", "res3", "hid3_d0", "hid3_d1", "hid3_d2", "hid3_d3", "y2_root0", "y2_root1"):
src/schedule.py:109:                stores.send_stripes(K, a["y0_root"], w2v.B.stripes, a["yB"])
src/schedule.py:110:                stores.send_stripes(K, a["y1_root"], ((0, 1), (256, 1)), a["y2"])
src/schedule.py:111:        stores.store(K, 0, a["y0_root"])
src/schedule.py:112:        stores.store(K, 1, a["y1_root"])
src/schedule.py:115:            stores.send_columns(K, a[f"y2_root{i}"], a[f"y3_{i}"])
src/schedule.py:117:        stores.store(K, 2, a[f"y2_root{i}"], 128 * i)
src/common/arena.py:2:SIZE = 207 * 1024
src/common/arena.py:20:        for name, shape in (("y0_root", [1280, 1024]), ("y1_root", [512, 1024]), ("y2_root0", [128, 2048]), ("y2_root1", [128, 2048])):
src/common/consts.py:2:KB = 1024
src/common/consts.py:3:PLAN = {
src/common/consts.py:4:    "ident": (203 * KB, (128, 128), BF16, 0, 17),
src/common/consts.py:5:    "power": (203 * KB + 256, (128, 8), F32, 0, 17),
src/common/consts.py:6:    "ones": (204 * KB, (1, 512), BF16, 0, 17),
src/common/consts.py:7:    "ident_f": (64 * KB + 512, (128, 128), F32, 0, 0),
src/common/exchange.py:26:def to_root(K, dst, parts):
src/common/stores.py:6:    exchange.to_root(K, dst, parts)
src/common/stores.py:8:    exchange.to_root(K, dst, lambda rank: [(dst[:, 256 * rank : 256 * rank + 256], src[:, :])])
src/aftf/plan.py:2:KB = 1024
(124 lines in all)
~~~

Answer: consts tiles lie at 64 and 203 to 204 KB, and arena.py line 20 allots the roots apart from the plan; so the printed plan lines show no live tile at 24 to 26 KB after wk2. The question for this run: with sg0 and sg1 there, does the read of yA succeed and the kernel pass?

The message names a read of yA by common_exchange to_root that meets bytes of sg0 and sg1. In olmo1/plan.py lines 16-17 sg0 and sg1 lie at 193 and 194 KB, 256 F32 values each; w2v/plan.py line 41 before the change places yA at 193 KB with 1024 BF16 values, 2 KB, so both share it. The old schedule sent yA before quarter 0. The changed schedule.py lines 96-97 run gateup.quarter(K, 0, ...), which writes sg by Silu, ahead of stores.send_stripes for yA; that reorder set the fault off. At 24 to 26 KB wk2, whose plan line ends at stage 10, has ended, res3 ends at 24 KB and gate3 begins at 26 KB.

~~~diff
--- a/src/olmo1/plan.py
+++ b/src/olmo1/plan.py
@@ -13,8 +13,8 @@
     "res3": (20 * KB, (32, 8, 256), BF16, 16, 17),
     **{f"hid3_s{q}": ((62 + q) * KB, (128, 2, 256), BF16, 16, 17) for q in range(4)},
     **{f"hid3_d{q}": ((102 + 8 * q) * KB, (128, 8, 512), BF16, 16, 17) for q in range(4)},
-    "sg0": (193 * KB, (128, 256), F32, 16, 16),
-    "sg1": (194 * KB, (128, 256), F32, 16, 16),
+    "sg0": (24 * KB, (128, 256), F32, 16, 16),
+    "sg1": (25 * KB, (128, 256), F32, 16, 16),
     **{f"y3_{i}": (66 * KB + 512 * i, (128, 256), BF16, 17, 17) for i in range(2)},
     "y2c": (16 * KB, (32, 8, 256), BF16, 15, 17),
     "vec3": (197 * KB + 320, (128, 16), F32, 0, 15),
~~~

The read of yA should no longer meet sg0 or sg1, and the new order of quarter 0 before the stripes stays. The kernel likely passes; the later quarters and the olmo1 loads have not yet been seen to run to the end.

~~~text
tile_stack_w2v_aftf_olmo1.py: 35 modules, 1114 lines
Relative error of output 0 in the simulator: 3.564e-03
Relative error of output 1 in the simulator: 4.761e-03
Relative error of output 2 in the simulator: 5.763e-03
1 passed
~~~

The fix was run again with one part left out at a time (lines of the changed kernel):
- src/olmo1/plan.py:16: needed; without it: E   concourse.bass_interp.WorkerFailure: Worker process crashed during simulation: 1 (exit code 1), 2 (exit code 1), 3 (exit code 1), 4 (exit code 1), 5 (exit code 1), 6 (exit code 1), 7 (exit code 1)
- src/schedule.py:51: needed; without it: E   concourse.bass_interp.WorkerFailure: Worker process crashed during simulation: 1 (exit code 1), 2 (exit code 1), 3 (exit code 1), 4 (exit code 1), 5 (exit code 1), 6 (exit code 1), 7 (exit code 1)

## Why

In src/w2v/attend.py the changed steps alternates flips between banks 4 and 6. With 21 steps before mlp A ups, unit 17 stayed in bank 6, part of pair3, while Banks in src/common/mlp.py handed out that bank; copy in section mlp_hidA_04 then met 150 nan elements in pair3. A sixth step in the last steps call removed that error. In the second run, to_root read yA where sg0 and sg1 shared its bytes, since the change ran quarter 0 ahead of the yA transfer. Moving both tiles to 24 and 25 KB passed; with either part left out, the run failed.

The first try slipped by mending bank 6 alone: quarter 0 already stood ahead of that transfer.

In these runs, a result awaiting a later reader held where nothing in between wrote its bytes, and failed where something did.

Read before the verdict: src/w2v/attend.py:1-80, src/w2v/attend.py:80-102, src/common/mlp.py:1-75, src/schedule.py:1-80, src/w2v/plan.py:1-62, src/common/stream.py:1-50, src/common/exchange.py:1-45.
